# Will this change to a Trainium2 kernel pass its check?

The kernel runs 3 model parts in a row (gemma, jetmoe, whisper) on the 8 cores of one Trainium2 chip. It is written with Tile and Bass and kept as a source tree under src/, which a build step joins into one file. The check builds it, runs it in the instruction-level simulator with the race detector on, and compares the outputs with a reference. The source before the change passes.

## The change

~~~diff
--- a/src/common/plan.py
+++ b/src/common/plan.py
@@ -29,8 +29,8 @@
     "late": (180608, 3712),
     "keep": (184320, 23808),
 }
-DENSE = {"w": (0, 24576), "hid": (110592, 11264), "x": (57344, 16384)}
-WHISPER_LOADED = [(32768, 18880), (86208, 3904)]
+DENSE = {"w": (0, 24576), "hid": (110592, 11264), "x": (65728, 16384)}
+WHISPER_LOADED = [(32768, 32960), (86208, 3904)]
 WHISPER = {
     "remote": (0, 32768),
     "first": (32768, 57344),
@@ -54,7 +54,7 @@
 CUT_BANKS = ({"vector": 0, "scalar": 1}, {"vector": 2, "scalar": 3}, {"vector": 4, "scalar": 5})
 AHEAD_BANKS = (((6, 0, 6, None),), ((7, 0, 2, None), (6, 2, 2, 0)), ((7, 0, 6, 1),))
 WHISPER_BANKS = {
-    "columns": 0, "qkv_rows": 1, "qkv_gb": (2, 3), "x_own": 6,
+    "columns": 0, "qkv_rows": 1, "qkv_gb": (5, 7), "x_own": 6,
     "qk": 6, "v": 7, "qk_turned": 5, "qkc_turned": 7,
     "self_scores": (6, 5, 7), "self_P": 6, "self_mix": 5,
     "project": (5, 6), "gram": 7,
--- a/src/jetmoe/down.py
+++ b/src/jetmoe/down.py
@@ -86,6 +86,7 @@
 def down_section(k, p):
     with k.sections.timed("down", cut_done(k, p)):
         down_pieces(k, p, range(0, COMPLETE[0] + 2))
+        k.tc.mark_branch_hint_location("overflow", "LikelyTaken")
         turn_ahead(k, p, 0)
         down_pieces(k, p, range(COMPLETE[0] + 2, COMPLETE[1] + 2))
         turn_ahead(k, p, 1)
--- a/src/jetmoe/order.py
+++ b/src/jetmoe/order.py
@@ -111,10 +111,11 @@
     down_section(k, p)
 def send_first(k):
     k.ahead_sent = [send_ahead(k, 0)]
+    k.ex.settle()
+    return k.nc.gpsimd.nop()
 def fallback(k):
-    k.ex.settle()
     flag = k.nc.values_load(k.flag[:], min_val=0, max_val=(N_CORES + 2) * E)
-    with k.tc.If(flag > 0, preferred_fallthrough_block=False, label="overflow"):
+    with k.tc.If(flag > 0, preferred_fallthrough_block=True, label="overflow"):
         recompute_dense(k)
 def handed(k, m, tokens):
     return turned_pairs(k, m, tokens)
--- a/src/schedule.py
+++ b/src/schedule.py
@@ -48,9 +48,10 @@
     jetmoe.load_routed(j, 3)
 def jetmoe_to_whisper(j, w):
     whisper.load(w)
-    jetmoe.send_first(j)
+    whisper.load_k(w, jetmoe.send_first(j))
     jetmoe.fallback(j)
+    whisper.open_exchange(w)
+    w.others = jetmoe.others(j, w.background, w.next_bank)
     whisper.take_input(w, j.ex, partial(jetmoe.handed, j), lambda: jetmoe.announce_ahead(j))
-    w.others = jetmoe.others(j, w.background, w.next_bank)
     w.drips += jetmoe.collections(j)
 
--- a/src/whisper/loads.py
+++ b/src/whisper/loads.py
@@ -19,7 +19,7 @@
     ins = k.ins
     heads, own = (2, [P, 5, 320]), [P, NK, CW]
     first, rest = vectors(k)
-    k.space.lay(k, "first", w_qkv=(3, own), mem=(NF, [P, D]), w_ck=heads, w_oO=[P, NC, CW], w_oC=[P, 2, CW])
+    k.space.lay(k, "first", w_qkv=(3, own), w_ck=heads, mem=(NF, [P, D]), w_oO=[P, NC, CW], w_oC=[P, 2, CW])
     k.space.lay(k, "first", w_cq=own, w_cv=heads)
     k.space.lay(k, "wide", w_coO=[P, NC, CW], w_coC=[64, 4, CW])
     memr = tiles_of(ins["mem"])
@@ -35,10 +35,10 @@
     w_cq = whole(k.w_cq, runs(ins["w_cq"], NK))
     k.stream.load("whisper_x", [*first, *w_qkv])
     k.stream.load("whisper_rows", rest)
-    k.k_loads = [mem[0], *halves(k.w_ck, wck), *mem[1:4], *w_o]
-    k.next_loads = [*mem[4:6], w_cq, *halves(k.w_cv, wcv)]
+    k.k_loads = [mem[0], *halves(k.w_ck, wck), *mem[1:3]]
+    k.next_loads = [mem[3], *w_o, *mem[4:6], w_cq, *halves(k.w_cv, wcv)]
 def load_k(k, after):
-    k.stream.load("whisper_k", k.k_loads, after=after, flight=IN_FLIGHT)
+    k.stream.load("whisper_k", k.k_loads, after=after)
 def load_next(k, after):
     k.stream.load("whisper_next", k.next_loads, after=after, flight=IN_FLIGHT)
 def load_late(k, after):
--- a/src/whisper/order.py
+++ b/src/whisper/order.py
@@ -40,51 +40,54 @@
     load_input(k)
     make_zeros(k, "first")
     constants(k)
+def open_exchange(k):
+    k.remote = remote_tiles(k)
+    k.ex = Exchange(k.net, [tile[:] for tile in k.remote], sends=19, lanes=1, stream="whisper", tally=True)
+    k.background = Background(k, kv_units(k), conflicts)
 def take_input(k, exchange, summands, announce):
     k.nc.scalar.preload_act_table_set("natural_log_exp_and_others")
+    for g in range(3):
+        k.others[f"turn{g}"]()
+    k.background.settle()
+    x = input_columns(k, exchange, summands, announce)
+    run(x, 1)
     k.lnA, out = feature_columns(k, k.rowsA, k.early_tile, "lnA", "columns")
     out()
-    fold_qkv(k, 0)
-    x = input_columns(k, exchange, summands, announce)
-    run(x, 1)
-    fold_qkv(k, 1)
     run(x)
-    fold_qkv(k, 2)
+    for i in range(3):
+        fold_qkv(k, i)
     k.fold_qkv.split()
-    k.remote = remote_tiles(k)
-    k.ex = Exchange(k.net, [tile[:] for tile in k.remote], sends=19, lanes=1, tally=True)
-    k.background = Background(k, kv_units(k), conflicts)
+    k.background.run("T00 T01 k_bias K00a")
     spread_qkv(k)
+    k.background.run("K01a K00b K01b")
 def self_attention(k):
     run, warm, others = k.background.run, partial(keep_warm, k), k.others
     project_qkv(k, 0)
-    load_k(k, k.mark["x"])
     project_qkv(k, 1)
+    load_next(k, k.mark["x"])
     more_constants(k)
     evacuate_qk(k)
     swap_c(k)
-    others["turn0"]()
     project_qkv(k, 2)
+    run("T10")
     self_transposes(k)
-    others["turn1"]()
+    run("T11")
     self_scores(k, 0)
     self_scores(k, 1)
     evacuate_v(k)
-    others["turn2"]()
-    run("T00 T01 k_bias K00a K01a")
-    warm(1, 0)
+    run("T20 K10 K11 T21")
     self_softmax(k, 0)
     self_softmax(k, 1)
     self_mix_transpose(k, (0, 1))
-    run("K00b K01b")
+    run("M0")
     self_mix(k, (0, 1))
     gather_mixO(k)
-    run("T10 T11 T20")
+    run("K20")
     self_transposes_c(k)
-    run("K10")
+    run("K21")
     self_scores(k, 2)
     self_softmax(k, 2)
-    run("K11")
+    run("T30 T31")
     self_mix_transpose(k, (2,))
     warm(1, 4)
     self_mix(k, (2,))
@@ -98,11 +101,10 @@
     run, others = k.background.run, k.others
     row_tables(k)
     late_constants(k)
-    run("own T21 M0 K20 K21 T30 T31")
+    run("own")
     k.background.settle()
     k.res1 = residual(k, k.xb, 4, 0, "res1")
     o_projection(k, lambda: run("K30"), lambda: run("norms"))
-    load_next(k, k.mark["o"])
     others["send2"]()
     run("K31 M2")
     others["add_ahead"]()
~~~

## Review

The change moves the dense x offset, the end of the first WHISPER_LOADED range and the two qkv_gb banks in src/common/plan.py. What does the whole memory plan in that file say about which byte ranges and banks lie where?

~~~text
$ cat -n src/common/plan.py | sed -n '1,80p'
1	from src.common.arena import check_apart
2	CONST = (210688, 1568)
3	GEMMA = {
4	    "h2": (0, 18432),
5	    "hid0": (18432, 18432),
6	    "hid1": (36864, 18432),
7	    "hid2": (55296, 18432),
8	    "hid3": (73728, 18432),
9	    "wo": (92160, 9216),
10	    "wr": (101376, 9216),
11	    "w0": (110592, 24576),
12	    "w1": (135168, 24576),
13	    "w2": (159744, 24576),
14	    "keep": (184320, 26368),
15	}
16	GEMMA_Y = (162176, 18432)
17	JETMOE = {
18	    "ring": (0, 90112),
19	    "hs_all": (90112, 11264),
20	    "s_ahead": (106496, 512),
21	    "mine2": (105472, 1024),
22	    "mine0": (159744, 1536),
23	    "xT": (110592, 16384),
24	    "recv": (126976, 8192),
25	    "rows": (135168, 8064),
26	    "ws": (143232, 11264),
27	    "early": (154496, 5248),
28	    "x": (162176, 18432),
29	    "late": (180608, 3712),
30	    "keep": (184320, 23808),
31	}
32	DENSE = {"w": (0, 24576), "hid": (110592, 11264), "x": (57344, 16384)}
33	WHISPER_LOADED = [(32768, 18880), (86208, 3904)]
34	WHISPER = {
35	    "remote": (0, 32768),
36	    "first": (32768, 57344),
37	    "memT": (90112, 15360),
38	    "late": (106496, 28672),
39	    "wide": (143232, 15744),
40	    "work": (180608, 22080),
41	    "x": (208128, 2560),
42	    "gain": (212256, 32),
43	}
44	WHISPER_EARLY = {"early": (110592, 16384)}
45	GEMMA_BANKS = {
46	    "xT": (0, 1, 6), "rot": 7, "k": 2, "v": 3, "q": (4, 5),
47	    "scores": 6, "turned": 1, "mix": 7,
48	    "gain": (2, 3), "y": (2, 3), "row_y": 1, "row_x": 1, "sum_y": 0, "sum_x": 6, "x1T": 0, "r2": 6,
49	    "w_gate": (4, 2), "w_up": (5, 3),
50	    "w_gate_piped": (0, 2, 4), "w_up_piped": (1, 3, 5),
51	    "y2": (6, 5), "row_z": (0, 0, 0, 1), "sum_z": (7, 2, 7, 0),
52	}
53	DOWN_BANKS = ((0, 3), (3, 3), (6, 3), (9, 3), (12, 2), (14, 2))
54	CUT_BANKS = ({"vector": 0, "scalar": 1}, {"vector": 2, "scalar": 3}, {"vector": 4, "scalar": 5})
55	AHEAD_BANKS = (((6, 0, 6, None),), ((7, 0, 2, None), (6, 2, 2, 0)), ((7, 0, 6, 1),))
56	WHISPER_BANKS = {
57	    "columns": 0, "qkv_rows": 1, "qkv_gb": (2, 3), "x_own": 6,
58	    "qk": 6, "v": 7, "qk_turned": 5, "qkc_turned": 7,
59	    "self_scores": (6, 5, 7), "self_P": 6, "self_mix": 5,
60	    "project": (5, 6), "gram": 7,
61	    "memT": (0, 1),
62	    "cq_rows": 0, "cq_gb": 5, "cq": 7, "cq_turned": 7, "cqc": 5,
63	    "scores": (0, 3), "P": (0, 1, 3, 4), "norm": 0, "mix": 2, "mix_c": 5,
64	    "up_gb": 4, "x2_turned": 7, "up": (0, 1, 2, 3, 4), "ln3": 6, "down": (7, 5, 0), "reduce": 4,
65	}
66	KV_BANKS = [2, 3, 4]
67	KV_BANKS_BESIDE_SCORES = [6, 7]
68	check_apart([JETMOE[r] for r in ("ws", "early", "late")], [GEMMA[r] for r in ("hid0", "h2", "wo")])
69	check_apart([WHISPER["x"], *WHISPER_LOADED], DENSE.values())
70	check_apart([JETMOE[r] for r in ("mine0", "mine2")], [*DENSE.values(), *(WHISPER[r] for r in WHISPER)])
71	check_apart([JETMOE[r] for r in ("x", "ws", "rows", "keep", "s_ahead", "recv", "early", "hs_all")], DENSE.values())
72	check_apart([JETMOE["x"]], [WHISPER[r] for r in WHISPER])
73	check_apart([JETMOE[r] for r in ("x", "ws", "rows", "keep", "s_ahead", "recv", "early")], WHISPER_EARLY.values())
74	assert GEMMA_Y == JETMOE["x"]
~~~

The plan showed "first" at 32768 for 57344 bytes, dense "x" at 57344, and check_apart comparing WHISPER_LOADED with DENSE at line 69. Which whisper tiles lie in "first", with which shapes, and which loads go into them?

~~~text
$ cat -n src/whisper/loads.py | sed -n '1,70p'
1	import concourse.bass as bass
2	from src.common.base import P, ts
3	from src.common.stream import in_steps, row, runs, tiles_of, whole
4	from src.whisper.config import CW, D, IN_FLIGHT, LATE_IN_FLIGHT, NC, NF, NK, NM, UP
5	def vectors(k):
6	    k.space.lay(k, "first", rowsA=[2, D], b_qkv=[1, 3 * CW], b_ck=[1, 320])
7	    k.space.lay(k, "first", rowsB=[4, D], rowsO=[3, CW], b_cv=[1, 320], b_cq=[1, CW], b_up=[1, UP])
8	    def rows(tile, names):
9	        return [tile], [(tile[n : n + 1], row(k.ins[s][:])) for n, s in enumerate(names.split())]
10	    qkv = [k.b_qkv], [(k.b_qkv[:, ts(n, CW)], row(k.ins["b_" + s][:])) for n, s in enumerate("qkv")]
11	    first = [rows(k.rowsA, "g_a b_a"), qkv]
12	    rest = [rows(k.b_ck, "b_ck"), rows(k.rowsB, "g_c b_c g_m b_m"), rows(k.rowsO, "b_o b_co b_down")]
13	    return first, [*rest, rows(k.b_cv, "b_cv"), rows(k.b_cq, "b_cq"), rows(k.b_up, "b_up")]
14	def own_gain(k):
15	    k.own_g = k.tile("gain", "own_g", [CW // 2, 2])
16	    mine = k.ins["g_a"][bass.ds(k.program.rank("scalar") * CW, CW)]
17	    k.stream.aside(k.nc.scalar, [(k.own_g[:], mine.rearrange("(q m) -> q m", m=2))])
18	def load_input(k):
19	    ins = k.ins
20	    heads, own = (2, [P, 5, 320]), [P, NK, CW]
21	    first, rest = vectors(k)
22	    k.space.lay(k, "first", w_qkv=(3, own), mem=(NF, [P, D]), w_ck=heads, w_oO=[P, NC, CW], w_oC=[P, 2, CW])
23	    k.space.lay(k, "first", w_cq=own, w_cv=heads)
24	    k.space.lay(k, "wide", w_coO=[P, NC, CW], w_coC=[64, 4, CW])
25	    memr = tiles_of(ins["mem"])
26	    wck, wcv = runs(ins["w_ck"], NK), runs(ins["w_cv"], NK)
27	    wo = ins["w_o"][:, :].rearrange("(i r) c -> r i c", r=320)
28	    mem = [whole(k.mem[f], memr[:, f]) for f in range(NF)]
29	    def halves(tiles, src):
30	        return [whole(t, src[:, 5 * n : 5 * n + 5]) for n, t in enumerate(tiles)]
31	    w_qkv = [whole(w, runs(ins["w_" + s], NK)) for w, s in zip(k.w_qkv, "qkv")]
32	    mid = ins["w_o"][:, :].rearrange("(i r) c -> i r c", r=320)[:, 128:192].rearrange("i (s q) c -> i s (q c)", q=2)
33	    w_o = [([k.w_oO], [(k.w_oO[:, 0::2], wo[0:128]), (k.w_oO[:, 1::2], wo[192:320])])]
34	    w_o += [([k.w_oC], [(k.w_oC[:].rearrange("p q c -> p (q c)"), mid)])]
35	    w_cq = whole(k.w_cq, runs(ins["w_cq"], NK))
36	    k.stream.load("whisper_x", [*first, *w_qkv])
37	    k.stream.load("whisper_rows", rest)
38	    k.k_loads = [mem[0], *halves(k.w_ck, wck), *mem[1:4], *w_o]
39	    k.next_loads = [*mem[4:6], w_cq, *halves(k.w_cv, wcv)]
40	def load_k(k, after):
41	    k.stream.load("whisper_k", k.k_loads, after=after, flight=IN_FLIGHT)
42	def load_next(k, after):
43	    k.stream.load("whisper_next", k.next_loads, after=after, flight=IN_FLIGHT)
44	def load_late(k, after):
45	    ins = k.ins
46	    k.space.lay(k, "late", w_up=[P, NK, UP], w_down=[P, NM, D])
47	    wco = ins["w_co"][:, :].rearrange("(i r) c -> r i c", r=320)
48	    wup = runs(ins["w_up"], NK)
49	    wd = in_steps(k.w_down, ins["w_down"][:, :].rearrange("(p m) c -> p m c", m=NM), 1)
50	    loads = [
51	        ([k.w_coO], [(k.w_coO[:, 0::2], wco[0:128]), (k.w_coO[:, 1::2], wco[192:320])]), whole(k.w_coC, wco[128:192]),
52	        in_steps(k.w_up, wup, 2), wd,
53	    ]
54	    k.stream.load("whisper_late", loads, after=after, flight=LATE_IN_FLIGHT)
~~~

The load lists put mem[0], the w_ck halves and mem tiles into "whisper_k"; the change issues them after send_first's nop. In which order does src/whisper/order.py run the input, the folds, the attention and the loads before the change?

~~~text
$ cat -n src/whisper/order.py | sed -n '1,80p'
1	from functools import partial
2	from src.common.arena import Space
3	from src.common.exchange import Exchange
4	from src.common.matmul import keep_warm, make_zeros
5	from src.common.plan import KV_BANKS_BESIDE_SCORES, WHISPER, WHISPER_BANKS, WHISPER_EARLY
6	from src.common.program import Layer
7	from src.common.steps import Background, run
8	from src.whisper.config import OFFSETS
9	from src.whisper.cross_attn import (
10	    cross_mix, cross_norm, cross_out, cross_scores, cross_softmax, cross_spread, cross_transpose, gather_cmix,
11	)
12	from src.whisper.cross_kv import conflicts, kv_units, swap_k, swap_v
13	from src.whisper.cross_query import (
14	    cross_q, cross_q_products, cross_q_tiles, cross_qc_tile, fold_cq, spread_cq, swap_cq,
15	)
16	from src.whisper.loads import load_input, load_k, load_late, load_next, own_gain
17	from src.whisper.mlp import exchange_partials, final_residual, fold_up, gather_output, mlp, reduce_columns
18	from src.whisper.plan import input_tiles, remote_tiles
19	from src.whisper.project import co_projection, input_columns, o_projection, residual
20	from src.whisper.self_attn import (
21	    evacuate_qk, evacuate_v, fold_qkv, gather_mixC, gather_mixO, project_qkv, self_mix, self_mix_transpose, self_scores,
22	    self_softmax, self_transposes, self_transposes_c, spread_qkv, swap_c,
23	)
24	from src.whisper.vectors import constants, feature_columns, late_constants, more_constants, row_tables
25	class Whisper(Layer):
26	    offsets = OFFSETS
27	    def __init__(self, program):
28	        super().__init__(program, "whisper", Space(program.arena, "whisper", WHISPER, WHISPER_BANKS))
29	        self.early_tile = partial(Space(program.arena, "whisper", WHISPER_EARLY, {}).tile, "early")
30	        self.work_tile = partial(self.tile, "work")
31	        self.mark = {}
32	        self.oT = None
33	        self.drips = []
34	def drip(k, n=1):
35	    for _ in range(min(n, len(k.drips))):
36	        k.drips.pop(0)()
37	def begin(k):
38	    own_gain(k)
39	def load(k):
40	    load_input(k)
41	    make_zeros(k, "first")
42	    constants(k)
43	def take_input(k, exchange, summands, announce):
44	    k.nc.scalar.preload_act_table_set("natural_log_exp_and_others")
45	    k.lnA, out = feature_columns(k, k.rowsA, k.early_tile, "lnA", "columns")
46	    out()
47	    fold_qkv(k, 0)
48	    x = input_columns(k, exchange, summands, announce)
49	    run(x, 1)
50	    fold_qkv(k, 1)
51	    run(x)
52	    fold_qkv(k, 2)
53	    k.fold_qkv.split()
54	    k.remote = remote_tiles(k)
55	    k.ex = Exchange(k.net, [tile[:] for tile in k.remote], sends=19, lanes=1, tally=True)
56	    k.background = Background(k, kv_units(k), conflicts)
57	    spread_qkv(k)
58	def self_attention(k):
59	    run, warm, others = k.background.run, partial(keep_warm, k), k.others
60	    project_qkv(k, 0)
61	    load_k(k, k.mark["x"])
62	    project_qkv(k, 1)
63	    more_constants(k)
64	    evacuate_qk(k)
65	    swap_c(k)
66	    others["turn0"]()
67	    project_qkv(k, 2)
68	    self_transposes(k)
69	    others["turn1"]()
70	    self_scores(k, 0)
71	    self_scores(k, 1)
72	    evacuate_v(k)
73	    others["turn2"]()
74	    run("T00 T01 k_bias K00a K01a")
75	    warm(1, 0)
76	    self_softmax(k, 0)
77	    self_softmax(k, 1)
78	    self_mix_transpose(k, (0, 1))
79	    run("K00b K01b")
80	    self_mix(k, (0, 1))
~~~

Hazards to decide: dense bytes against whisper_k, ring bytes, banks 5 and 7 of qkv_gb, the background units moved forward, the whisper block left open, the nop order. The whisper order calls turn0 to turn2 through k.others, which jetmoe's others() builds. Which steps do turn0 to turn2, send2 and add_ahead run?

~~~text
$ cat -n src/jetmoe/order.py | sed -n '121,190p'
121	def announce_ahead(k):
122	    k.ex.announce(k.ahead_sent[0])
123	def open_root(k):
124	    k.ex_root = Exchange(k.net, [k.y[:]], sends=N_GROUPS * (TB - 1) + 1, lanes=1, stream="root")
125	def others(k, background, bank):
126	    steps, rows = {}, {}
127	    def send_rest():
128	        k.ahead_sent.append(send_ahead(k, 1))
129	    def send(g):
130	        background.settle()
131	        rows[g] = send_rows(k, g)
132	    def send_shared_rows():
133	        rows["shared"] = shared_rows_exchange(k)
134	    def add(g):
135	        if g == 0:
136	            k.ex.announce(rows["shared"])
137	        k.ex.announce(rows[g])
138	        background.play(sum_rows(k, g, bank))
139	    def add_ahead():
140	        k.ex.announce(k.ahead_sent[1])
141	        background.play(sum_ahead(k, bank))
142	    for g in range(N_GROUPS):
143	        steps[f"turn{g}"] = lambda g=g: background.play(turn_rows(k, g, bank))
144	        steps[f"send{g}"], steps[f"add{g}"] = (lambda g=g: send(g)), (lambda g=g: add(g))
145	    steps.update(send_rest=send_rest, send_shared=send_shared_rows, add_ahead=add_ahead, done=k.ex.settle)
146	    return dict(steps, open_root=lambda: open_root(k))
147	def collections(k):
148	    parts = [lambda g=g, b=b: collect(k, g, b) for g in range(N_GROUPS) for b in range(1, TB)]
149	    return [lambda: collect_ahead(k), *parts]
150	def collected(k):
151	    k.ex_root.root_arrived([k.y[:]])
152	    look_back(k.nc, [k.y])
153	    return [lambda _, b=b: store(k, b) for b in range(TB)]
~~~

The background units now run earlier; what do Background.run, play and settle in src/common/steps.py do?

~~~text
$ cat -n src/common/steps.py | sed -n '1,80p'
1	def run(steps, count=None):
2	    while count is None or count > 0:
3	        try:
4	            next(steps)
5	        except StopIteration:
6	            return
7	        if count is not None:
8	            count -= 1
9	def play(*steps):
10	    for step in steps:
11	        if callable(step):
12	            step()
13	        elif isinstance(step, tuple):
14	            run(*step)
15	        else:
16	            run(step)
17	class Background:
18	    def __init__(self, k, units, conflicts):
19	        self.k, self.units, self.conflicts = k, units, conflicts
20	        self.copy_out, self.pending, self.loads = None, "", []
21	    def run(self, names, load=1):
22	        for name in names.split():
23	            assert not (self.pending and self.conflicts(self.pending, name)), (self.pending, name)
24	            self.play([self.units.pop(name)], name)
25	            for _ in range(min(load, len(self.loads))):
26	                self.loads.pop(0)(self.k.last)
27	    def play(self, units, name=""):
28	        for unit in units:
29	            copy_out = unit()
30	            self.settle()
31	            self.copy_out, self.pending = copy_out, name
32	    def settle(self):
33	        if self.copy_out:
34	            self.copy_out()
35	        self.copy_out, self.pending = None, ""
36	    def load_rest(self, instruction):
37	        while self.loads:
38	            self.loads.pop(0)(instruction)
~~~

The whisper order imports conflicts, kv_units, swap_k and swap_v from src/whisper/cross_kv.py. Which tiles, banks and engines do the units T00 to K31 use, and which must follow which?

~~~text
$ cat -n src/whisper/cross_kv.py | sed -n '1,80p'
1	from src.common.base import ALU, BF16, F32, P, ts
2	from src.common.evacuate import copy, shifted
3	from src.common.matmul import accumulate, turn
4	from src.common.plan import KV_BANKS
5	from src.whisper.config import HF, NF, NK
6	from src.whisper.vectors import vector_units
7	ON_ACT = (1, 2)
8	def conflicts(pending, name):
9	    return pending[0] == "T" and name[0] != "T" and pending[1] == name[1]
10	def kv_units(k):
11	    nc = k.nc
12	    k.space.lay(k, "memT", memT=[P, NK, HF])
13	    k.space.lay(k, "remote", kn=[P, 2 * HF], kco=[P, HF], vn=[P, NF, 320])
14	    k.space.lay(k, "remote", F32, b_ckf=[P, 3])
15	    k.kv_banks = list(KV_BANKS)
16	    def bank():
17	        k.kv_banks.append(k.kv_banks.pop(0))
18	        return k.kv_banks[-1]
19	    k.next_bank = bank
20	    def frames(f):
21	        return slice(128 * f, 128 * f + 128)
22	    def transpose(f, half):
23	        def unit():
24	            pt = k.bank("memT", [P, 5, 128], BF16, turn=half)
25	            blocks = [k.mem[f][:, 5 * half + a :: NK] for a in range(5)]
26	            k.last = turn(nc, [pt[:, a, :] for a in range(5)], blocks, k.const.ident)
27	            dst = k.memT[:, 5 * half : 5 * half + 5, frames(f)]
28	            return lambda: copy(nc, "scalar" if half or f in ON_ACT else "vector", dst, pt[:])
29	        return unit
30	    def k_heads(f, n):
31	        cell = {}
32	        dst, bias = k.kn[:, HF * n + 128 * f : HF * n + 128 * f + 128], k.b_ckf[:, n : n + 1]
33	        cols = slice(192 * n, 192 * n + 128)
34	        def multiply(half):
35	            pairs = [(k.w_ck[half][:, a, cols], k.memT[:, 5 * half + a, frames(f)]) for a in range(5)]
36	            k.last = accumulate(nc, cell["ps"][:], pairs, start=half == 0, stop=half == 1)
37	        def first():
38	            cell["ps"] = k.bank(bank(), [P, 128])
39	            multiply(0)
40	        def second():
41	            multiply(1)
42	            return lambda: shifted(nc, "scalar" if n or f in ON_ACT else "vector", dst, cell["ps"][:], bias)
43	        def whole():
44	            first()
45	            return second()
46	        return first, second, whole
47	    def k_middle(f):
48	        def unit():
49	            ps = k.bank(bank(), [P, 128])
50	            for a in range(NK):
51	                for b in range(2):
52	                    nc.tensor.matmul(
53	                        ps[ts(b, 64), :], lhsT=k.w_ck[a // 5][:, a % 5, 128:192], rhs=k.memT[:, a, frames(f + b)],
54	                        start=a == 0, stop=a == NK - 1,
55	                    )
56	            def out():
57	                for b in range(2):
58	                    shifted(nc, "scalar", k.kco[0:64, frames(f + b)], ps[ts(b, 64), :], k.b_ckf[ts(b, 64), 2:3])
59	            return out
60	        return unit
61	    def v_frames(f):
62	        cell = {}
63	        def multiply(half):
64	            pairs = [(k.memT[:, 5 * half + a, frames(f)], k.w_cv[half][:, a, :]) for a in range(5)]
65	            k.last = accumulate(nc, cell["ps"][:], pairs, start=half == 0, stop=half == 1)
66	        def first():
67	            cell["ps"] = k.bank(bank(), [P, 320])
68	            multiply(0)
69	        def second():
70	            ps = cell["ps"]
71	            multiply(1)
72	            return lambda: nc.vector.tensor_tensor(out=k.vn[:, f, :], in0=ps[:], in1=k.b_cvb[:], op=ALU.add)
73	        return [first, second]
74	    k_bias, norms, own, v_bias = vector_units(k, bank)
75	    units = dict(k_bias=k_bias, norms=norms, own=own, v_bias=v_bias)
76	    for f in range(NF):
77	        v = v_frames(f)
78	        for n in range(2):
79	            units[f"T{f}{n}"] = transpose(f, n)
80	            for part, unit in zip(("a", "b", ""), k_heads(f, n)):
~~~

fold_qkv, spread_qkv and project_qkv come from src/whisper/self_attn.py, and qkv_gb moves to banks 5 and 7. When are the qkv_gb, qk and v banks opened and read there?

~~~text
$ cat -n src/whisper/self_attn.py | sed -n '1,80p'
1	import concourse.bass as bass
2	from src.common.base import BF16, F32, P, ts
3	from src.common.evacuate import copy
4	from src.common.matmul import accumulate, multiply_out, turn, turn_out
5	from src.common.softmax import divide, exponentials, row_maximum
6	from src.whisper.config import CW, NK, SCALE, T
7	from src.whisper.fold import Fold
8	def fold_qkv(k, i):
9	    if i == 0:
10	        k.fold_qkv = Fold(k, "qkv", k.early_tile, k.w_qkv, k.b_qkv)
11	    k.fold_qkv.products(i, k.lnA[:], "qkv_rows")
12	def spread_qkv(k):
13	    k.fold_qkv.spread("qkv_gb")
14	def project_qkv(k, n):
15	    if n == 0:
16	        k.qk_ps = k.bank("qk", [T, 2, CW])
17	        k.v_ps = k.bank("v", [T, CW])
18	    ps = k.v_ps[:] if n == 2 else k.qk_ps[:, n, :]
19	    last = accumulate(k.nc, ps, [(k.X0[:, a, :], k.w_qkv[n][:, a, :]) for a in range(NK)])
20	    k.mark.setdefault("x", last)
21	def evacuate_qk(k):
22	    k.fold_qkv.moments(k.ST0[:])
23	    k.qk = k.tile("work", "qk", [T, 2, CW])
24	    k.fold_qkv.apply(k.qk[:].rearrange("t n c -> t (n c)"), k.qk_ps[:].rearrange("t n c -> t (n c)"), 0, 2)
25	def evacuate_v(k):
26	    k.v = k.early_tile("v", [T, CW])
27	    k.fold_qkv.apply(k.v[:], k.v_ps[:], 2, 1)
28	def swap_c(k):
29	    def moves(par):
30	        at = (128, 0)[par]
31	        return [(1, [(k.qkc_in[:, n, :], k.qk[:, n, at : at + 32])]) for n in range(2)]
32	    k.ex.pair(moves)
33	def self_transposes(k):
34	    k.qkT = k.early_tile("qkT", [P, 2, T])
35	    turn_out(k, "vector", k.qkT[:], "qk_turned", [k.qk[:, n, bass.ds(k.o_at, 128)] for n in range(2)])
36	def self_transposes_c(k):
37	    ptc = k.bank("qkc_turned", [64, 2, T], BF16)
38	    k.qkcT = k.tile("work", "qkcT", [64, 2, T])
39	    for n in range(2):
40	        blocks = [k.qk[:, n, bass.ds(k.c_at, 32)], k.qkc_in[:, n, :]]
41	        turn(k.nc, [ptc[0:32, n, :], ptc[32:64, n, :]], blocks, k.const.ident)
42	    copy(k.nc, "vector", k.qkcT[:], ptc[:])
43	def self_scores(k, h):
44	    if h == 0:
45	        k.s_ps = [k.bank("self_scores", [T, T], turn=n) for n in range(2)]
46	        k.s_mx, k.s_nm, k.s_sum, k.s_rl = (k.tile("work", n, [T, 3], F32) for n in ("s_mx", "s_nm", "s_sum", "s_rl"))
47	        k.sP = k.tile("work", "sP", [T, 3, T])
48	    if h == 2:
49	        k.s_ps.append(k.bank("self_scores", [T, T], turn=2))
50	        q, kk = k.qkcT[:, 0, :], k.qkcT[:, 1, :]
51	    else:
52	        q, kk = k.qkT[ts(h, 64), 0, :], k.qkT[ts(h, 64), 1, :]
53	    s, hh = k.s_ps[h][:], slice(h, h + 1)
54	    accumulate(k.nc, s, [(k.const.ident[:T, :T], k.mask[:]), (q, kk)])
55	    row_maximum(k.nc, k.s_mx[:, hh], k.s_nm[:, hh], s, SCALE)
56	def self_softmax(k, h):
57	    hh = slice(h, h + 1)
58	    exponentials(k.nc, k.sP[:, h, :], k.s_ps[h][:], k.s_nm[:, hh], k.s_sum[:, hh], SCALE)
59	    divide(k.nc, k.sP[:, h, :], k.s_sum[:, hh], k.s_rl[:, hh])
60	def self_mix_transpose(k, heads):
61	    k.sPT = k.tile("work", "sPT" + ("O" if len(heads) == 2 else "C"), [T, len(heads), T])
62	    turn_out(k, "vector", k.sPT[:], "self_P", [k.sP[:, h, :] for h in heads])
63	def self_mix(k, heads):
64	    nc = k.nc
65	    if len(heads) == 2:
66	        mo = k.bank("self_mix", [P, 2, T])
67	        for j in range(2):
68	            nc.tensor.matmul(
69	                mo[:, j, :], lhsT=k.v[:, bass.ds(k.o_at, 128)], rhs=k.sPT[:, j, :], start=True, stop=True
70	            )
71	        k.mixO = k.tile("work", "mixO", [P, T])
72	        copy(nc, "vector", k.mixO[0:64, :], mo[0:64, 0, :])
73	        copy(nc, "scalar", k.mixO[64:128, :], mo[64:128, 1, :])
74	    else:
75	        k.mixC = k.tile("work", "mixC", [32, T])
76	        multiply_out(k, "vector", k.mixC[:], "self_mix", [(k.v[:, bass.ds(k.c_at, 32)], k.sPT[:, 0, :])])
77	def gather_mixO(k):
78	    k.ex.gather(k.MO[:], k.mixO[:])
79	def gather_mixC(k):
80	    k.ex.everyone(k.MC[:], k.mixC[:], repeat="R (s q) t -> S (R s) q t", sizes=dict(s=16, q=2))
~~~

self_attn.py lines 12 to 17 showed spread_qkv opening qkv_gb, then project_qkv(k, 0) opening qk in bank 6 and v in bank 7. Does Fold in src/whisper/fold.py copy the qkv_gb banks out, or does apply still read PSUM after v is opened?

~~~text
$ cat -n src/whisper/fold.py | sed -n '1,70p'
1	from src.common.base import ALU, F32, ts
2	from src.common.evacuate import copy, split_in_two
3	from src.common.matmul import accumulate
4	from src.common.norms import rsqrt_by_log, shared_moments, variance
5	from src.whisper.config import CW, EPS, NK, T
6	class Fold:
7	    def __init__(self, k, name, tile, weights, bias):
8	        self.k, self.name, self.tile, self.weights, self.bias = k, name, tile, weights, bias
9	        self.width = CW * len(weights)
10	    def products(self, i, gains, role):
11	        if i == 0:
12	            self.ps = self.k.bank(role, [2, self.width])
13	        pairs = [(gains[:, a, :], self.weights[i][:, a, :]) for a in range(NK)]
14	        pairs.append((self.k.second[:], self.bias[:, ts(i, CW)]))
15	        self.k.last = accumulate(self.k.nc, self.ps[:, ts(i, CW)], pairs)
16	    def split(self):
17	        rows = self.tile(self.name + "_rows", [2, self.width], F32)
18	        copy(self.k.nc, "vector", rows[:], self.ps[:])
19	        self.terms = self.tile(self.name + "_terms", [2, 2, self.width])
20	        split_in_two(self.k.nc, self.terms[:, 0, :], self.terms[:, 1, :], rows[:])
21	    def spread(self, role):
22	        k = self.k
23	        self.gb = self.tile(self.name + "_gb", [T, 2, self.width], F32)
24	        for n in range(2):
25	            ps = k.bank(role, [T, self.width], turn=n)
26	            accumulate(k.nc, ps[:], [(k.row_of[:, n, :], self.terms[:, part, :]) for part in range(2)])
27	            copy(k.nc, "scalar", self.gb[:, n, :], ps[:])
28	    def moments(self, shares):
29	        st = self.tile(self.name + "_tot", [T, 4], F32)
30	        self.nmean = shared_moments(self.k.nc, st, shares)
31	        self.rstd = self.tile(self.name + "_rstd", [T, 1], F32)[:]
32	        rsqrt_by_log(self.k.nc, self.rstd, variance(self.k.nc, st, EPS))
33	    def apply(self, out, ps, first, n):
34	        nc, cols = self.k.nc, slice(first * CW, (first + n) * CW)
35	        tmp = self.tile(f"{self.name}_tmp{first}", [T, n * CW], F32)
36	        nc.vector.scalar_tensor_tensor(
37	            out=tmp[:], in0=self.gb[:, 0, cols], scalar=self.nmean, in1=ps, op0=ALU.mult, op1=ALU.add
38	        )
39	        nc.vector.scalar_tensor_tensor(
40	            out=out, in0=tmp[:], scalar=self.rstd, in1=self.gb[:, 1, cols], op0=ALU.mult, op1=ALU.add
41	        )
~~~

fold.py line 27 copies qkv_gb to SBUF, so v in bank 7 follows a scalar copy. jetmoe/order.py showed the names turn_rows, turned_pairs, send_ahead and recompute_dense but not their files. Where are they defined, and where are hs_all, the root exchange and the remote tiles named?

~~~text
$ grep -rnE 'def (turn_rows|turned_pairs|send_ahead|turn_ahead|recompute_dense|timed|counted|start_after|input_tiles|remote_tiles|send_rows|sum_ahead)|hs_all|open_root|settle\(' src
src/jetmoe/down.py:45:def turn_ahead(k, p, i):
src/jetmoe/fallback.py:132:def recompute_dense(k):
src/jetmoe/shared.py:47:        sent.append(k.ex.everyone(k.hs_all[:, js, :], src, announce=False, lane=False, **how))
src/jetmoe/shared.py:52:    pairs = [(k.hs_all[:, j, ts(b, P)], k.wsd[:, j, :]) for j in range(FSJ)]
src/jetmoe/order.py:81:    remote = [k.hs_all, k.s_ahead, *k.ahead_recv, *k.y_recv]
src/jetmoe/order.py:115:    k.ex.settle()
src/jetmoe/order.py:123:def open_root(k):
src/jetmoe/order.py:130:        background.settle()
src/jetmoe/order.py:146:    return dict(steps, open_root=lambda: open_root(k))
src/jetmoe/plan.py:41:    lay("hs_all", hs_all=[P, FSJ, T])
src/jetmoe/plan.py:42:    k.yw = k.tile("hs_all", "yw", [P, ND, 2, N_CORES, 16], at=0)
src/jetmoe/routed.py:83:        (p.sent, TB): [k.s_send, k.hs_all, k.wsd],
src/jetmoe/ahead.py:36:def send_ahead(k, i):
src/jetmoe/ahead.py:57:def turned_pairs(k, m, tokens):
src/jetmoe/ahead.py:61:def sum_ahead(k, bank):
src/jetmoe/combine.py:5:def turn_rows(k, g, bank):
src/jetmoe/combine.py:16:def send_rows(k, g):
src/whisper/order.py:92:    others["open_root"]()
src/whisper/order.py:102:    k.background.settle()
src/whisper/order.py:113:    k.background.settle()
src/whisper/order.py:117:    bg.settle()
src/whisper/order.py:130:    bg.settle()
src/whisper/order.py:178:    k.ex.settle()
src/whisper/plan.py:3:def input_tiles(k):
src/whisper/plan.py:7:def remote_tiles(k):
src/gemma/order.py:115:    k.ex.settle()
src/gemma/order.py:156:            k.ex_hid.settle()
src/gemma/order.py:157:            k.ex.settle()
src/gemma/order.py:175:    k.ex_hid.settle()
src/gemma/order.py:176:    k.ex_out.settle()
src/common/sections.py:9:    def counted(self, name, kind, n):
src/common/sections.py:11:    def timed(self, name, done):
src/common/plan.py:19:    "hs_all": (90112, 11264),
src/common/plan.py:71:check_apart([JETMOE[r] for r in ("x", "ws", "rows", "keep", "s_ahead", "recv", "early", "hs_all")], DENSE.values())
src/common/steps.py:30:            self.settle()
src/common/steps.py:32:    def settle(self):
src/common/exchange.py:126:    def settle(self):
src/common/ordering.py:3:def start_after(tc, what, instruction):
~~~

The grep showed yw in "hs_all" at offset 0, bytes that memT also takes from 90112. turn_rows and send_rows were found in src/jetmoe/combine.py, lines 5 and 16. Which tiles do they read and write?

~~~text
$ cat -n src/jetmoe/combine.py | sed -n '1,60p'
1	from src.common.base import BF16, P, SP, ts
2	from src.common.evacuate import copy
3	from src.common.matmul import accumulate, turn
4	from src.jetmoe.config import GROUPS, ROWS, TB
5	def turn_rows(k, g, bank):
6	    first, n = GROUPS[g]
7	    def unit(u):
8	        def products():
9	            ps = k.bank(bank(), [P, n, P], BF16)
10	            blocks = [k.yw[:, first + a, u].rearrange("p s r -> p (s r)") for a in range(n)]
11	            k.last = turn(k.nc, [ps[:, a, :] for a in range(n)], blocks, k.const.ident)
12	            rows = k.y_send[g][:, u, :].rearrange("p (n c) -> p n c", c=P)
13	            return lambda: copy(k.nc, "scalar" if u else "vector", rows, ps[:])
14	        return products
15	    return [unit(u) for u in range(2)]
16	def send_rows(k, g):
17	    pattern = "R (S r) u f -> S (R r) u f"
18	    return k.ex.scatter(k.y_recv[g][:], k.y_send[g][:], pattern, announce=False)
19	def sum_rows(k, g, bank):
20	    first, n = GROUPS[g]
21	    n_units = 1 if n <= 4 else 2
22	    def unit(i):
23	        def products():
24	            cols = ts(i, n * P // n_units)
25	            sx = k.sx[0 : k.pair.shape[0], :][:, first * P + cols.start : first * P + cols.stop]
26	            ps = k.bank(bank(), [k.pair.shape[1], cols.stop - cols.start])
27	            pairs = [(k.pair[:], sx)] + [(k.weigh[:, u, :], k.y_recv[g][:, u, cols]) for u in range(2)]
28	            k.last = accumulate(k.nc, ps[:], pairs)
29	            return lambda: copy(k.nc, "scalar" if i else "vector", k.mine[g][:, cols], ps[:])
30	        return products
31	    return [unit(i) for i in range(n_units)]
32	def collect(k, g, b):
33	    first, n = GROUPS[g]
34	    cols = slice(first * P, (first + n) * P)
35	    k.ex_root.root(
36	        lambda rank: [(k.y[ts(rank, ROWS), b, cols], k.mine[g][ts(b - 1, ROWS), :])], [k.y[:]], own=True, wait=False
37	    )
38	def store(k, b):
39	    for _, rank in k.net.peers.arms([SP]):
40	        if not rank:
41	            k.stream.store([(k.out[ts(b, P), :], k.y[:, b, :])])
~~~

whisper_k now writes 51648 to 65728 earlier, bytes of the ring; does the done map near line 83 of src/jetmoe/routed.py release every ring slot and yw before later writers?

~~~text
$ cat -n src/jetmoe/routed.py | sed -n '50,110p'
50	    p.up.run([(j, f) for j in range(UP_START + TB + 1, ND) for f in range(NF)])
51	def activate_gate(k, p):
52	    nc = k.nc
53	    for b in range(N_BANKS):
54	        n = min(PER_BANK, NF - PER_BANK * b)
55	        nc.scalar.wait_ge(p.filled, b + 1)
56	        nc.scalar.activation(k.sg[:, PER_BANK * b : PER_BANK * b + n, :], bank_view(k.ps[b], n), ACTF.Silu).then_inc(
57	            p.gated, 1
58	        )
59	def multiply_up(k, p):
60	    nc = k.nc
61	    for b in range(N_BANKS):
62	        n = min(PER_BANK, NF - PER_BANK * b)
63	        sl = slice(PER_BANK * b, PER_BANK * b + n)
64	        nc.vector.wait_ge(p.filled, N_BANKS + b + 1)
65	        nc.vector.tensor_tensor(k.hid[:, sl, :], bank_view(k.ps[b], n), k.sg[:, sl, :], ALU.mult).then_inc(
66	            p.upped, 1
67	        )
68	def gate_section(k, p):
69	    used = [k.hsT, k.hs_last, k.sg_last, k.rstd, k.const.ident, *k.ring.slots, k.sg, k.hT, k.gT, k.slot_rstd, *k.ps]
70	    with k.sections.timed("gate", {(p.tile3, 4): used}):
71	        shared_activate(k, TB - 1, p)
72	        evacuate_gathered(k, range(BLOCKS_BEFORE, ND - 1), signal=p.blocks)
73	        gate_projection(k, p)
74	        activate_gate(k, p)
75	def up_start_section(k, p):
76	    slots = k.ring.holding(N_PIECES, N_PIECES + (UP_START * NF - 1) // BLOCKS_PER_PIECE)
77	    with k.sections.timed("up_start", {(p.started, 1): [*slots, k.hT, *k.ps]}):
78	        p.up = Projection(k, p, 1)
79	        up_projection_start(k, p)
80	def up_section(k, p):
81	    slots = k.ring.holding(N_PIECES + UP_START * NF // BLOCKS_PER_PIECE, 2 * N_PIECES - 1)
82	    done = {
83	        (p.sent, TB): [k.s_send, k.hs_all, k.wsd],
84	        (p.summed, TB): [*slots, k.hid, k.zeros, *k.ps],
85	        (p.upped, N_BANKS): [k.sg, k.hT],
86	    }
87	    with k.sections.timed("up", done):
88	        up_projection_rest(k, p)
89	        take_shared_rows(k, p)
90	        multiply_up(k, p)
~~~

The up section's done map at routed.py lines 82 to 86 releases slots, hs_all and banks; the down section stays unread, and the hint call lands between its pieces. What does cut_done release in src/jetmoe/down.py?

~~~text
$ cat -n src/jetmoe/down.py | sed -n '40,98p'
40	def cut_ahead(k, p, g, name):
41	    nc, b = k.nc, CUT_BANKS[g][name]
42	    at, n = DOWN_BANKS[b]
43	    getattr(nc, name).wait_ge(p.full[g], 1)
44	    copy(nc, name, k.ahead_cut[:, at : at + n, :], bank_view(k.ps[b], n, width=AHEAD)).then_inc(p.ahead_cut, 1)
45	def turn_ahead(k, p, i):
46	    nc, (first, n, g) = k.nc, PARTS[i]
47	    nc.tensor.wait_ge(p.ahead_cut, sum(len(CUT_BANKS[h]) for h in range(g + 1)))
48	    for b, at, count, before in AHEAD_BANKS[i]:
49	        if before is not None:
50	            nc.tensor.wait_ge(p.ahead, ahead_banks(before))
51	        rows = k.ps[b][0:AHEAD, :].bitcast(BF16)
52	        blocks = [k.ahead_cut[:, first + at + a, :] for a in range(count)]
53	        turn(nc, [rows[:, ts(a, P)] for a in range(count)], blocks, k.const.ident, raises=(p, [p.ahead_turned]))
54	def ahead_banks(i):
55	    return sum(len(banks) for banks in AHEAD_BANKS[: i + 1])
56	def copy_ahead(k, p, i, n, name):
57	    nc, (first, _, _) = k.nc, PARTS[i]
58	    b, at, count, _ = AHEAD_BANKS[i][n]
59	    getattr(nc, name).wait_ge(p.ahead_turned, ahead_banks(i - 1) + n + 1)
60	    column = (first + at) * P
61	    dst = k.ahead_send[0][:, column : column + count * P] if column < NEXT_D else k.ahead_send[1][:]
62	    copy(nc, name, dst, k.ps[b][0:AHEAD, :].bitcast(BF16)[:, 0 : count * P]).then_inc(p.ahead, 1)
63	def cut_windows(k, p, g, name):
64	    nc, b = k.nc, CUT_BANKS[g][name]
65	    at, n = DOWN_BANKS[b]
66	    for c in range(N_CORES):
67	        src = bank_view(k.ps[b], n)[:, :, bass.ds(k.start_of[c], WIN)].rearrange("p a (u r) -> p a u r", u=2)
68	        dst = k.yw[:, at : at + n, :, c, :]
69	        last = copy(nc, name, dst, src)
70	    last.then_inc(p.cut[g], 1)
71	def cut_group(k, p, g, name, urgent=(), later=()):
72	    cut_ahead(k, p, g, name)
73	    for i, n in urgent:
74	        copy_ahead(k, p, i, n, name)
75	    cut_windows(k, p, g, name)
76	    for i, n in later:
77	        copy_ahead(k, p, i, n, name)
78	def cut_done(k, p):
79	    done = {(p.cut[g], len(CUT_BANKS[g])): [k.ps[b] for b in CUT_BANKS[g].values()] for g in range(N_GROUPS)}
80	    done[p.cut[N_GROUPS - 1], len(CUT_BANKS[N_GROUPS - 1])] += [k.yw, k.hid, k.const.ident]
81	    done[p.ahead, ahead_banks(1)] = [k.ahead_send[0], k.ps[6]]
82	    done[p.ahead, ahead_banks(2)] = [k.ahead_send[1], k.ahead_cut, k.ps[7]]
83	    for n in range(SPENT_FROM, len(DOWN)):
84	        done[p.spent, n + 1] = k.ring.holding(2 * N_PIECES + n, 2 * N_PIECES + n)
85	    return done
86	def down_section(k, p):
87	    with k.sections.timed("down", cut_done(k, p)):
88	        down_pieces(k, p, range(0, COMPLETE[0] + 2))
89	        turn_ahead(k, p, 0)
90	        down_pieces(k, p, range(COMPLETE[0] + 2, COMPLETE[1] + 2))
91	        turn_ahead(k, p, 1)
92	        down_pieces(k, p, range(COMPLETE[1] + 2, len(DOWN)))
93	        turn_ahead(k, p, 2)
94	        cut_group(k, p, 0, "vector")
95	        cut_group(k, p, 1, "vector", urgent=[(1, 0)])
96	        cut_group(k, p, 2, "vector")
97	        cut_group(k, p, 0, "scalar", later=[(0, 0)])
98	        cut_group(k, p, 1, "scalar", urgent=[(1, 1)])
~~~

Lines 78 to 85 of down.py release banks 0 to 7, yw and ring slots from SPENT_FROM on. Stream order, the semaphore budget and the hint inside a timed section stay open. Does the check accept the changed kernel?

## Verdict

1. The change loads whisper_k before the dense branch, opens the whisper exchange on its own stream before the input, and runs turn0 to turn2 and the first key units earlier.
2. Dense bytes: the first range of WHISPER_LOADED ends at 32768 + 32960 = 65728, where DENSE x starts; DENSE x ends at 65728 + 16384 = 82112, below 86208. w_ck now precedes mem, and 18880 + 2 x 5 x 320 x 2 + 3 x 2560 = 32960 if D is 1280, likely since config was not read. mem[3] moves to load_next.
3. Ring bytes: loads follow releases in routed.py 69 and 82-86 and down.py 83-84; SPENT_FROM was not read, so full cover is likely.
4. yw and memT share 90112. turn_rows reads yw and background.settle comes before T00 writes memT; down.py 80 releases yw after the last cut.
5. Banks: Fold.spread copies banks 5 and 7 to SBUF (fold.py 27) before project_qkv opens 6 and 7. split reads bank 1 before T01. K00a and K01a take separate turns of banks 2, 3, 4.
6. Units: T pairs are settled before their K or M0; conflicts has no hit.
7. settle keeps its place before the branch; the nop follows it.
8. Open: order between streams, semaphore budget, the hint inside the down section. The root exchange on a named stream is a precedent, not proof. The stream weighs most; likely it holds.

Forecast: passes.

## The check

~~~text
tile_stack_gemma_jetmoe_whisper.py: 52 modules, 3332 lines
Relative error of output 0 in the simulator: 7.891e-03
Relative error of output 1 in the simulator: 8.938e-03
Relative error of output 2 in the simulator: 9.926e-03
1 passed
~~~

## What the pass rests on

The check passed: the changed kernel is accepted. The order most worth testing is turn0 to turn2 reading yw before T00 writes memT over the same bytes. What do the Tile docs say of a tile placed over another tile that is read later?

~~~text
$ grep -rnE 'offset=|tile slot|waiting for tile|potentially conflicting|overlap.*(tile|release)|release.*(overlap|slot)|manual_schedule' docs/trainium-docs/programming-models/02-tile.md
(library or docs, not printed)
~~~

Which lines of src/whisper/order.py hold range(3), background.settle and the first background.run?

~~~text
$ grep -rnE 'range\(3\)|turn\{g\}|background\.settle|background\.run|spread_qkv\(k\)|fold_qkv\.split' src/whisper/order.py
49:    for g in range(3):
50:        k.others[f"turn{g}"]()
51:    k.background.settle()
57:    for i in range(3):
59:    k.fold_qkv.split()
60:    k.background.run("T00 T01 k_bias K00a")
61:    spread_qkv(k)
62:    k.background.run("K01a K00b K01b")
64:    run, warm, others = k.background.run, partial(keep_warm, k), k.others
101:    run, others = k.background.run, k.others
105:    k.background.settle()
114:    k.background.run("V%d0 V%d1" % (f, f))
115:    k.background.settle()
118:    bg, run, others = k.background, k.background.run, k.others
~~~

The docs page 02-tile.md, section on tile offsets, says of SBUF and PSUM tiles placed by hand with offset= that the first write to one is held back until earlier-written tiles on those bytes are used for the last time. What does the check report when the three turns come after T00 and K00a on the tensor queue?

The three turns stand before T00 in take_input. yw and memT both start at byte 90112, so T00's copy into memT, its first write, must wait for the last use of yw, which is the last transpose of turn2 on the tensor engine. With the turns after K00a, K00a waits on the tensor queue for T00's copy, and that copy waits for turn2 behind K00a on the same queue. With that order fixed, Tile's scheduler should find no way forward at the build.

~~~diff
--- a/src/whisper/order.py
+++ b/src/whisper/order.py
@@ -46,9 +46,6 @@
     k.background = Background(k, kv_units(k), conflicts)
 def take_input(k, exchange, summands, announce):
     k.nc.scalar.preload_act_table_set("natural_log_exp_and_others")
-    for g in range(3):
-        k.others[f"turn{g}"]()
-    k.background.settle()
     x = input_columns(k, exchange, summands, announce)
     run(x, 1)
     k.lnA, out = feature_columns(k, k.rowsA, k.early_tile, "lnA", "columns")
@@ -58,6 +55,9 @@
         fold_qkv(k, i)
     k.fold_qkv.split()
     k.background.run("T00 T01 k_bias K00a")
+    for g in range(3):
+        k.others[f"turn{g}"]()
+    k.background.settle()
     spread_qkv(k)
     k.background.run("K01a K00b K01b")
 def self_attention(k):
~~~

Deadlock at the build is likely: Tile's scheduler should report a tile slot that is never released, with memT waiting for yw and the yw transposes standing behind K00a on the tensor engine; no core should run.

~~~text
tile_stack_gemma_jetmoe_whisper.py: 52 modules, 3332 lines
E   concourse.bass_interp.DeadlockException: Deadlock detected!
E   Tile whisper_memT_7671 (needed by I-7780, InstTensorCopy from src/common/evacuate.py:5) is waiting for a slot of tag 'offset=90112 bytes=15360 bufs=1 align_bytes=32' of pool 'sbuf' (bufs=1); live tiles on the bytes of that tag's free slots: jetmoe_yw_3564.
E   If tiles on the same bytes must be live at the same time, give one of them other bytes, for example with offset= or a larger ring window.
Core 0 deadlocked waiting for tile slot whisper_memT_7671 (space=SB, bytes=1966080, tag=Some("offset=90112 bytes=15360 bufs=1 align_bytes=32_sbuf_95")) in I-7780
Core 0 deadlocked waiting for tile slot whisper_memT_7671 (space=SB, bytes=1966080, tag=Some("offset=90112 bytes=15360 bufs=1 align_bytes=32_sbuf_95")) in I-7774
(cores stuck: [0]; every core's waits and its program are in check.log)
1 failed
~~~

## Why

In src/common/plan.py, hs_all (holding yw) and memT both start at byte 90112. In the changed take_input of src/whisper/order.py, turn0 to turn2, whose transposes read yw (src/jetmoe/combine.py), come before T00, whose copy writes memT (src/whisper/cross_kv.py); that version passed. The patch put the turns behind K00a on the tensor engine; K00a multiplies with memT, so it needs T00's copy. By 02-tile.md, the first write to an SBUF tile placed with offset= is held back until earlier-written tiles on those bytes are used for the last time. The build deadlocked: memT waited for a slot while yw was live on its bytes. The runs do not isolate the change's other parts. In the source before the change and in the version that passed, the three turns preceded T00; with the turns after K00a, the build deadlocked.

Read before the verdict: src/common/plan.py:1-80, src/whisper/loads.py:1-70, src/whisper/order.py:1-80, src/jetmoe/order.py:121-190, src/common/steps.py:1-80, src/whisper/cross_kv.py:1-80, src/whisper/self_attn.py:1-80, src/whisper/fold.py:1-70, src/jetmoe/combine.py:1-60, src/jetmoe/routed.py:50-110, src/jetmoe/down.py:40-98.
